# Will this change to a Trainium2 kernel pass its check?

The kernel runs 4 model parts in a row (aimv2, gmlpb, mamba370, rnnt) on the 8 cores of one Trainium2 chip. It is written with Tile and Bass and kept as a source tree under src/, which a build step joins into one file. The check builds it, runs it in the instruction-level simulator with the race detector on, and compares the outputs with a reference. The source before the change passes.

## The change

~~~diff
--- a/src/aimv2/front.py
+++ b/src/aimv2/front.py
@@ -126,5 +126,5 @@
             flips = [lambda sec, n=n, step=step: step(sec, self.s[n][:, 0:FREE], self.cs[n]) for n, step in enumerate(own)]
             self.rounds(SPLIT, ROWS + 2, Filler(flips))
 SPLIT = 8
-LAG = 3
+LAG = 2
 
--- a/src/common/stream.py
+++ b/src/common/stream.py
@@ -8,18 +8,39 @@
     def __init__(self, env):
         self.env = env
         self.sems = [env.tc.alloc_semaphore(f"load{n}") for n in range(RING)]
+        self.slots = [[env.tc.alloc_semaphore(f"piece{turn}{n}") for n in range(FLIGHT)] for turn in range(2)]
         self.count, self.gate = 0, None
     def hold(self, gate):
         self.gate = gate
+    def _begin(self, done):
+        section = self.env.tc.tile_critical(name=f"load{self.count}", done=done)
+        gate, self.count, self.gate = self.gate, self.count + 1, None
+        return section, gate
     def load(self, tile, *pairs):
-        env, sync, sem = self.env, self.env.nc.sync, self.sems[self.count % RING]
-        with env.tc.tile_critical(name=f"load{self.count}", done={(sem, 16 * len(pairs)): [tile]}):
-            if self.gate is not None:
-                sync.wait_ge(self.gate.sem, 1)
+        sync, sem = self.env.nc.sync, self.sems[self.count % RING]
+        section, gate = self._begin({(sem, 16 * len(pairs)): [tile]})
+        with section:
+            if gate is not None:
+                sync.wait_ge(gate.sem, 1)
             for out, in_ in pairs:
                 sync.dma_start(out=out, in_=in_).then_inc(sem, 16)
-        self.count, self.gate = self.count + 1, None
-        return tile
+    def load_gently(self, tile, pairs, flight=None):
+        sync, slots = self.env.nc.sync, self.slots[self.count % 2][: flight or FLIGHT]
+        counts = [len(range(n, len(pairs), len(slots))) for n in range(len(slots))]
+        section, gate = self._begin({(sem, 16 * n): [tile] for sem, n in zip(slots, counts) if n})
+        with section:
+            if gate is not None:
+                sync.wait_ge(gate.sem, 1)
+            for n, (out, in_) in enumerate(pairs):
+                sem, before = slots[n % len(slots)], n // len(slots)
+                if before:
+                    sync.wait_ge(sem, 16 * before)
+                sync.dma_start(out=out, in_=in_).then_inc(sem, 16)
+FLIGHT = 3
+def pieces(out, src, n):
+    k = out.shape[1]
+    edges = [k * i // n for i in range(n + 1)]
+    return [(out[:, lo:hi], src[:, lo:hi]) for lo, hi in zip(edges, edges[1:])]
 def tiles(ap, p=128):
     return ap.rearrange("(k p) m -> p k m", p=p)
 
--- a/src/gmlpb/weights.py
+++ b/src/gmlpb/weights.py
@@ -1,7 +1,7 @@
 from src.common import tokens
 from src.common.env import ALU, AXIS_X, BF16, F32
 from src.common.pe import flips, product
-from src.common.stream import tiles
+from src.common.stream import pieces, tiles
 from src.common.vectors import Columns, rows_of
 from src.gmlpb.config import DIM, FT, HALF, K, OWN, TOKENS, U, WIDE
 TILES = TOKENS // 128
@@ -17,7 +17,7 @@
     src = tiles(env.ins["gmlpb_w_in0"][:])
     if name == "out":
         w = env.keep("g.wout", [OWN, U, DIM], BF16)
-        env.stream.load(w, (w[:], tiles(env.ins["gmlpb_w_out0"][:], OWN)))
+        env.stream.load_gently(w, pieces(w[:], tiles(env.ins["gmlpb_w_out0"][:], OWN), 4))
     else:
         lo = {"side": HALF, "main": 0}[name]
         w = env.keep("g.w" + name, [128, K, HALF], BF16)
--- a/src/mamba370/weights.py
+++ b/src/mamba370/weights.py
@@ -1,7 +1,7 @@
 from concourse import bass
 from src.common.env import ACT, ALU, BF16, F32
 from src.common.pe import matmul
-from src.common.stream import tiles
+from src.common.stream import pieces, tiles
 from src.common.vectors import Columns, rows_of
 from src.mamba370.config import DIM, KJ, KO, OWN_HEADS, T, TAPS, UT, VAL, VT
 FOLDED = (("m.wu", "m.wue", UT * 128), ("m.wz", "m.wze", VAL), ("m.wdt", "m.wdte", OWN_HEADS))
@@ -38,7 +38,11 @@
 def load_out(env, half):
     n = KO // 2
     w = env.tile(f"m.wo{half}", [128, n, DIM], BF16)
-    env.stream.load(w, (w[:], tiles(env.ins["mamba370_w_o"][128 * n * half : 128 * n * (half + 1)])))
+    src = tiles(env.ins["mamba370_w_o"][128 * n * half : 128 * n * (half + 1)])
+    if half:
+        env.stream.load_gently(w, pieces(w[:], src, 8))
+    else:
+        env.stream.load(w, (w[:], src))
     env.kept.setdefault("m.wo", []).append(w)
 def diagonals(env):
     vec, table, ident = env["m.vec"], env["m.cols"], env["c.ident"]
--- a/src/rnnt/weights.py
+++ b/src/rnnt/weights.py
@@ -1,6 +1,6 @@
 from src.common.env import BF16
 from src.common.pe import flips
-from src.common.stream import tiles
+from src.common.stream import pieces, tiles
 from src.common.vectors import Columns, rows_of
 from src.rnnt.config import DIM, GATES, K, SEQS, U, UP
 BIAS = {"b_in": (0, GATES), "b_mup": (GATES, UP), "b_mdown": (GATES + UP, DIM), "b_o": (GATES + UP + DIM, DIM)}
@@ -23,5 +23,5 @@
     shapes = {"w_in": ("r.win", K, GATES), "w_back": ("r.wback", K, GATES), "w_o": ("r.wo", K, DIM), "w_mup": ("r.wup", K, UP), "w_mdown": ("r.wdown", U, DIM)}
     key, k, m = shapes[name]
     t = env.keep(key, [128, k, m], BF16)
-    env.stream.load(t, (t[:], tiles(env.ins["rnnt_" + name][:])))
+    env.stream.load_gently(t, pieces(t[:], tiles(env.ins["rnnt_" + name][:]), 8 if k > K else 4), 2 if name in ("w_mup", "w_mdown") else None)
 
--- a/src/schedule.py
+++ b/src/schedule.py
@@ -34,9 +34,9 @@
     norms.constants(env)
     consts.upper(env, 512)
     embed.columns(env)
-    loads.rows(env, 0, 4)
+    loads.rows(env, 0, 3)
     loads.qkv(env)
-    loads.rows(env, 4, 10)
+    loads.rows(env, 3, 10)
     loads.wo(env)
     loads.gate_up(env, 0, 0)
     loads.gate_up(env, 0, 1)
@@ -120,7 +120,7 @@
     for name in ("w_back", "w_in", "w_o"):
         rnnt_weights.load(env, name)
     gated.send(env["m.prod1"][:])
-    run_steps(env, "states", states + recur.opening(env) + mamba_weights.gain(env, 1), 3)
+    run_steps(env, "states", mamba_weights.gain(env, 1)[:5] + states + recur.opening(env), 3)
     arrived = Gate(env, "gated")
     leave.project(env, arrived)
     env.stream.hold(arrived)
~~~

## Review

The change splits loads into pieces counted on slot semaphores, alters LAG from 3 to 2, moves rows between load calls and reorders a step list. The question here is what src/schedule.py orders around these loads and steps.

~~~text
$ cat -n src/schedule.py | sed -n '1,80p'
1	from contextlib import ExitStack
2	from src.aimv2 import back, embed, emit, front, plan as aimv2_plan, weights as loads
3	from src.common import consts, norms
4	from src.common.arena import Arena, Buf
5	from src.common.env import Env
6	from src.common.filler import Filler
7	from src.common.section import Section
8	from src.common.store import Store
9	from src.common.stream import Gate, Stream
10	from src.common.warm import warm
11	from src.gmlpb import inner, outer, plan as gmlpb_plan, weights as gmlpb_weights
12	from src.mamba370 import core, enter, leave, mixer, plan as mamba_plan, weights as mamba_weights
13	from src.rnnt import head as rnnt_head, plan as rnnt_plan, recur, weights as rnnt_weights
14	STAGES = """a.embed a.attend a.wo a.f0 a.f1 a.f2 a.f3 a.down a.emit g.in g.pos g.out m.in m.proj m.ssm m.out r.in r.rec r.head end""".split()
15	SHARED = [
16	    Buf("c.ident", 256, "a.embed", "end"),
17	    Buf("c.ones", 256, "a.embed", "end"),
18	    Buf("c.upper", 1024, "a.embed", "end"),
19	    Buf("c.minus_half", 4, "a.embed", "end"),
20	    Buf("c.eps", 4, "a.embed", "end"),
21	]
22	BUFS = SHARED + aimv2_plan.BUFS + gmlpb_plan.BUFS + mamba_plan.BUFS + rnnt_plan.BUFS
23	BANKS = aimv2_plan.BANKS
24	def run(tc, ins, outs):
25	    with ExitStack() as stack:
26	        env = Env(tc, ins, outs, Arena(tc, stack, STAGES, BUFS, BANKS))
27	        stack.enter_context(tc.manual_schedule())
28	        env.stream = Stream(env)
29	        layers(env)
30	def layers(env):
31	    env.nc.scalar.preload_act_table_set("natural_log_exp_and_others")
32	    consts.identity(env)
33	    consts.ones(env)
34	    norms.constants(env)
35	    consts.upper(env, 512)
36	    embed.columns(env)
37	    loads.rows(env, 0, 4)
38	    loads.qkv(env)
39	    loads.rows(env, 4, 10)
40	    loads.wo(env)
41	    loads.gate_up(env, 0, 0)
42	    loads.gate_up(env, 0, 1)
43	    embed.own_rows(env)
44	    permute = gmlpb_weights.load_positions(env)
45	    loads.gate_up(env, 1, 0)
46	    own = embed.own_steps(env)
47	    loads.gate_up(env, 1, 1)
48	    vectors = gmlpb_weights.vectors(env)
49	    loads.gate_up(env, 2, 0)
50	    loads.gate_up(env, 2, 1)
51	    attention = front.Front(env)
52	    attention.emit_embed()
53	    heads = embed.exchange(env, 0)
54	    attention.emit(Filler(permute))
55	    heads.send(env["a.mix0"][:])
56	    heads = embed.exchange(env, 1)
57	    attention.emit_rest(own)
58	    loads.gate_up(env, 3, 0)
59	    loads.gate_up(env, 3, 1)
60	    heads.send(env["a.mix1"][:])
61	    env.whole_banks()
62	    arrived = Gate(env, "heads")
63	    back.project(env, arrived, [env["a.vec"].step])
64	    env.stream.hold(arrived)
65	    for c in (4, 5):
66	        loads.gate_up(env, c, 0)
67	        loads.gate_up(env, c, 1)
68	    mamba_weights.vectors(env)
69	    for n in range(4):
70	        loads.down(env, n)
71	    side = inner.exchange(env)
72	    sums = gmlpb_weights.sums(env)
73	    first = Filler(vectors, gmlpb_weights.positions(env), sums[:2])
74	    back.hidden(env, env["a.chunks"], 0, 12, first)
75	    mamba_weights.load(env)
76	    taps, shift = mamba_weights.diagonals(env), gmlpb_weights.shift(env)
77	    second = Filler(sums[2:], [env["m.vec"].step], taps[:6], shift[:1], taps[6:10], shift[1:2], taps[10:14], shift[2:], taps[14:])
78	    back.hidden(env, env["a.chunks"], 12, 22, second)
79	    folds = Filler(mamba_weights.fold(env))
80	    for name in ("side", "main"):
~~~

Open hazards: slot semaphores reused by count parity, empty pieces, gain steps cut at five. The step list of gain(env, 1) is cut with [:5], and pieces cuts the output weight along its second axis. How many steps does gain return, what do they read, and what shapes are set?

~~~text
$ cat -n src/mamba370/weights.py | sed -n '1,80p'
1	from concourse import bass
2	from src.common.env import ACT, ALU, BF16, F32
3	from src.common.pe import matmul
4	from src.common.stream import tiles
5	from src.common.vectors import Columns, rows_of
6	from src.mamba370.config import DIM, KJ, KO, OWN_HEADS, T, TAPS, UT, VAL, VT
7	FOLDED = (("m.wu", "m.wue", UT * 128), ("m.wz", "m.wze", VAL), ("m.wdt", "m.wdte", OWN_HEADS))
8	def vectors(env):
9	    nc, ins, pid = env.nc, env.ins, env.pid
10	    taps = ins["mamba370_taps"]
11	    parts = [("g_a", rows_of(ins["mamba370_g_a"][:])), ("g_o", rows_of(ins["mamba370_g_o"][:]))]
12	    for j in range(TAPS):
13	        parts.append((f"val{j}", taps[j, bass.ds(pid * VAL, VAL)].rearrange("(n p) -> n p", p=128)))
14	        parts.append((f"pg{j}", taps[j, 2048:2304].rearrange("(n p) -> n p", p=128)))
15	    env.kept["m.vec"] = Columns(env, "m.cols", parts)
16	    raw = env.keep("m.dtb", [OWN_HEADS, 2], BF16)
17	    nc.sync.dma_start(out=raw[:, 0:1], in_=ins["mamba370_dt_bias"][:].unsqueeze(1))
18	    raw = env.keep("m.araw", [128, OWN_HEADS], BF16)
19	    nc.sync.dma_start(out=raw[:], in_=ins["mamba370_a_log"][:].partition_broadcast(128))
20	    raw = env.keep("m.skipr", [2, VT], BF16)
21	    nc.sync.dma_start(out=raw[:], in_=ins["mamba370_skip"][:].rearrange("(f h) -> h f", h=2))
22	    ident = env.keep("m.id32", [OWN_HEADS, OWN_HEADS], F32)
23	    nc.gpsimd.memset(ident[:], 0.0)
24	    nc.gpsimd.affine_select(out=ident[:], in_=ident[:], pattern=[[-1, OWN_HEADS]], compare_op=ALU.not_equal, fill=1.0, base=0, channel_multiplier=1)
25	    half = env.keep("m.half", [2, 128], BF16)
26	    nc.gpsimd.memset(half[:], 1.0)
27	    nc.gpsimd.affine_select(out=half[:], in_=half[:], pattern=[[1, 128]], compare_op=ALU.is_ge, fill=0.0, base=0, channel_multiplier=-64)
28	    nc.gpsimd.affine_select(out=half[:], in_=half[:], pattern=[[-1, 128]], compare_op=ALU.is_ge, fill=0.0, base=63, channel_multiplier=64)
29	def load(env):
30	    ins, pid, cols = env.ins, env.pid, UT * 128
31	    wu = env.keep("m.wu", [128, 2 * KJ, cols], BF16)
32	    own = tiles(ins["mamba370_w_u"][:, bass.ds(pid * VAL, VAL)])
33	    env.stream.load(wu, (wu[:, :, 0:VAL], own), (wu[:, :, VAL:], tiles(ins["mamba370_w_u"][:, 2048:2304])))
34	    for key, name, n in (("m.wz", "w_z", VAL), ("m.wdt", "w_dt", OWN_HEADS)):
35	        w = env.keep(key, [128, 2 * KJ, n], BF16)
36	        env.stream.load(w, (w[:], tiles(ins["mamba370_" + name][:])))
37	    env.keep("m.conv", [128, UT, TAPS, 128], BF16)
38	def load_out(env, half):
39	    n = KO // 2
40	    w = env.tile(f"m.wo{half}", [128, n, DIM], BF16)
41	    env.stream.load(w, (w[:], tiles(env.ins["mamba370_w_o"][128 * n * half : 128 * n * (half + 1)])))
42	    env.kept.setdefault("m.wo", []).append(w)
43	def diagonals(env):
44	    vec, table, ident = env["m.vec"], env["m.cols"], env["c.ident"]
45	    half, out = env.keep("m.halfg", [128, 2 * KJ], F32), env["m.conv"]
46	    def halve(sec):
47	        sec.do("dve", [sec.cell(table)], [sec.cell(half)], "tensor_scalar", out=half[:], in0=vec["g_a"], scalar1=0.5, scalar2=None, op0=ALU.mult)
48	    def diagonal(sec, f, j):
49	        tap = vec[f"val{j}"][:, f : f + 1] if f < VT else vec[f"pg{j}"][:, f - VT : f - VT + 1]
50	        sec.do("dve", [sec.cell(ident), sec.cell(table)], [sec.part(out)], "tensor_scalar", out=out[:, f, j, :], in0=ident[:], scalar1=tap, scalar2=None, op0=ALU.mult)
51	    return [halve] + [lambda sec, f=f, j=j: diagonal(sec, f, j) for f in range(UT) for j in range(TAPS)]
52	def fold(env):
53	    table = env["m.cols"]
54	    tmps = [env.tile("m.wtmp", [128, UT * 128], F32) for _ in range(2)]
55	    outs = {dst: env.keep(dst, [128, KJ, n], BF16) for _, dst, n in FOLDED}
56	    def add(sec, src, dst, n, j):
57	        w, out, whole = env[src], outs[dst], tmps[j % 2]
58	        g, cg = (env["m.halfg"], sec.cell(env["m.halfg"])) if src == "m.wz" else (env["m.vec"]["g_a"], sec.cell(table))
59	        t = whole[:, 0:n]
60	        sec.do("dve", [sec.cell(w), cg], [sec.cell(whole)], "tensor_scalar", out=t, in0=w[:, KJ + j, :], scalar1=g[:, KJ + j : KJ + j + 1], scalar2=None, op0=ALU.mult)
61	        sec.do("dve", [sec.cell(w), sec.cell(whole)], [sec.part(out)], "scalar_tensor_tensor", out=out[:, j, :], in0=w[:, j, :], scalar=g[:, j : j + 1], in1=t, op0=ALU.mult, op1=ALU.add)
62	    return [lambda sec, a=a, b=b, n=n, j=j: add(sec, a, b, n, j) for a, b, n in FOLDED for j in range(KJ)]
63	def small(env):
64	    out, skips = env.keep("m.a", [128, OWN_HEADS], F32), env.keep("m.dskip", [128, VT, 128], BF16)
65	    raw, half, skip, ident = env["m.araw"], env["m.half"], env["m.skipr"], env["c.ident"]
66	    def step(sec):
67	        sec.do("act", [sec.cell(raw)], [sec.cell(out)], "activation", out=out[:], in_=raw[:], func=ACT.Exp)
68	        sec.do("dve", [], [sec.cell(out)], "tensor_scalar", out=out[:], in0=out[:], scalar1=-1.0, scalar2=None, op0=ALU.mult)
69	        ps, bank = env.banks[7], sec.bank(env.banks[7])
70	        sec.pe([sec.cell(half), sec.cell(skip)], [bank], [matmul(ps[:, 0:VT], half[:], skip[:], True, True)])
71	        for f in range(VT):
72	            sec.do("dve", [bank, sec.cell(ident)], [sec.cell(skips)], "tensor_scalar", out=skips[:, f, :], in0=ident[:], scalar1=ps[:, f : f + 1], scalar2=None, op0=ALU.mult)
73	    return [step]
74	def gain(env, half):
75	    table, g, n = env["m.cols"], env["m.vec"]["g_o"], KO // 2
76	    wo = env["m.wo"][half]
77	    def step(sec, k):
78	        col = g[:, n * half + k : n * half + k + 1]
79	        sec.do("dve", [sec.cell(table)], [sec.part(wo)], "tensor_scalar", out=wo[:, k, :], in0=wo[:, k, :], scalar1=col, scalar2=None, op0=ALU.mult)
80	    return [lambda sec, k=k: step(sec, k) for k in range(n)]
~~~

gain(env, 1) returns KO // 2 steps at line 80 of src/mamba370/weights.py, one per slice of the second output half. What is KO?

~~~text
$ grep -rnE . src/mamba370/config.py
1:TOKENS, HALF, DIM = 512, 512, 1024
2:HEADS, HEAD, STATE = 32, 64, 128
3:OWN_HEADS = HEADS // 8
4:VAL = OWN_HEADS * HEAD
5:VT = VAL // 128
6:UT = VT + 2
7:INNER = 2048
8:KJ = HALF // 128
9:KO = INNER // 128
10:T = TOKENS // 128
11:TAPS = 4
12:OWN = 64
13:PACK = TOKENS + sum(TOKENS - 128 * (r + 1) for r in range(T - 1))
~~~

Whether slices beyond the five kept gain steps matter depends on where the output weight is read. Does leave.project multiply by every slice of m.wo?

~~~text
$ cat -n src/mamba370/leave.py | sed -n '1,70p'
1	from src.common.env import ALU, BF16, F32
2	from src.common.norms import rstd_wide
3	from src.common.pe import flips, matmul
4	from src.common.section import Section
5	from src.mamba370.config import DIM, INNER, KJ, KO, OWN
6	NJ = DIM // 128
7	def tile(env, sec, j, f):
8	    wo, got, ps, n = env["m.wo"], env[f"m.got{f}"], env.banks[1 + j // KJ], KO // 2
9	    out = ps[:, OWN * (j % KJ) : OWN * (j % KJ + 1)]
10	    rows = [wo[(2 * r + f) // n][:, (2 * r + f) % n, 128 * j : 128 * (j + 1)] for r in range(8)]
11	    calls = [matmul(out, rows[r], got[:, r, :], j % KJ + f + r == 0, f == 1 and r == 7, check=False) for r in range(8)]
12	    sec.pe([sec.cell(got), *(sec.cell(w) for w in wo)], [sec.bank(ps)], calls)
13	def add(env, sec, half):
14	    rstd, x, y, ps = env["m.rstd"], env["g.yT"], env["m.yT"], env.banks[1 + half]
15	    t = env.tile("m.t", [128, KJ, OWN], F32)
16	    cols = ps[:, 0 : KJ * OWN].rearrange("p (j t) -> p j t", j=KJ)
17	    sec.do("dve", [sec.bank(ps), sec.cell(rstd)], [sec.cell(t)], "tensor_tensor", out=t[:], in0=cols, in1=rstd[:].unsqueeze(1).to_broadcast([128, KJ, OWN]), op=ALU.mult)
18	    sec.do("dve", [sec.cell(t), sec.cell(x)], [sec.cell(y)], "tensor_tensor", out=y[:, KJ * half : KJ * (half + 1), :], in0=t[:], in1=x[:, :, 0:OWN], op=ALU.add)
19	def project(env, gate):
20	    ones = env["c.ones"]
21	    env.keep("m.yT", [128, NJ, OWN], BF16)
22	    rstd = env.keep("m.rstd", [128, OWN], F32)
23	    with Section(env, "mleave") as sec:
24	        ps, bank = env.banks[0], sec.bank(env.banks[0])
25	        for f in range(2):
26	            got, sq = env[f"m.got{f}"], env.tile("m.sq", [128, 8, OWN], BF16)
27	            sec.do("dve", [sec.cell(got)], [sec.cell(sq)], "tensor_tensor", out=sq[:], in0=got[:], in1=got[:], op=ALU.mult)
28	            tile(env, sec, 0, f)
29	            sec.pe([sec.cell(sq), sec.cell(ones)], [bank], [matmul(ps[:, 0:OWN], ones[:], sq[:, r, :], f + r == 0, f == 1 and r == 7) for r in range(8)])
30	            if f:
31	                gate.open(sec, "pe")
32	                rstd_wide(env, sec, rstd[:], ps[:, 0:OWN], INNER, bank, sec.cell(rstd))
33	            for j in range(1, KJ):
34	                tile(env, sec, j, f)
35	        add(env, sec, 0)
36	def rest(env):
37	    y, ident, out = env["m.yT"], env["c.ident"], env.keep("m.y", [OWN, DIM], BF16)
38	    def rows(sec, half):
39	        ps, js = env.banks[1 + half], range(KJ * half, KJ * (half + 1))
40	        tr = ps[0:OWN].bitcast(BF16)[:, 0 : 128 * KJ].rearrange("p (j d) -> p j d", j=KJ)
41	        sec.pe([sec.cell(y), sec.cell(ident)], [sec.bank(ps)], flips([tr[:, j - js[0], :] for j in js], [y[:, j, :] for j in js], ident[:]))
42	        sec.do("act", [sec.bank(ps)], [sec.part(out)], "copy", out=out[:, 128 * js[0] : 128 * (js[0] + KJ)].rearrange("p (j d) -> p j d", j=KJ), in_=tr)
43	    halves = [lambda sec, j=j, f=f: tile(env, sec, j, f) for f in range(2) for j in range(KJ, NJ)]
44	    return [lambda sec: rows(sec, 0)] + halves + [lambda sec: add(env, sec, 1), lambda sec: rows(sec, 1)]
~~~

Dropped gain steps would matter unless another place applies them. Where else in src is gain, m.wo or g_o used?

~~~text
$ grep -rnE 'gain\(|m\.wo|g_o|m\.cols' src
src/schedule.py:104:    run_steps(env, "gain", mamba_weights.gain(env, 0), 9)
src/schedule.py:123:    run_steps(env, "states", states + recur.opening(env) + mamba_weights.gain(env, 1), 3)
src/mamba370/plan.py:13:    Buf("m.wo0", KO // 2 * DIM * 2, "a.down", "r.rec"),
src/mamba370/plan.py:14:    Buf("m.wo1", KO // 2 * DIM * 2, "g.out", "r.rec"),
src/mamba370/plan.py:15:    Buf("m.cols", 64 * 4, "a.f0", "m.out"),
src/mamba370/plan.py:16:    Buf("m.cols.raw", 256, "a.f0", "a.f3"),
src/mamba370/leave.py:8:    wo, got, ps, n = env["m.wo"], env[f"m.got{f}"], env.banks[1 + j // KJ], KO // 2
src/mamba370/weights.py:11:    parts = [("g_a", rows_of(ins["mamba370_g_a"][:])), ("g_o", rows_of(ins["mamba370_g_o"][:]))]
src/mamba370/weights.py:15:    env.kept["m.vec"] = Columns(env, "m.cols", parts)
src/mamba370/weights.py:40:    w = env.tile(f"m.wo{half}", [128, n, DIM], BF16)
src/mamba370/weights.py:42:    env.kept.setdefault("m.wo", []).append(w)
src/mamba370/weights.py:44:    vec, table, ident = env["m.vec"], env["m.cols"], env["c.ident"]
src/mamba370/weights.py:53:    table = env["m.cols"]
src/mamba370/weights.py:74:def gain(env, half):
src/mamba370/weights.py:75:    table, g, n = env["m.cols"], env["m.vec"]["g_o"], KO // 2
src/mamba370/weights.py:76:    wo = env["m.wo"][half]
~~~

In src/rnnt/weights.py the number of pieces depends on whether k is above K. What values do the rnnt constants have?

~~~text
$ grep -rnE . src/rnnt/config.py
1:DIM, GATES, UP = 512, 1536, 2048
2:STEPS, SEQS = 10, 6
3:ROWS = STEPS * SEQS
4:K = DIM // 128
5:G = GATES // 128
6:U = UP // 128
~~~

The number of pieces for w_out0 is four against its U axis. What value has U in gmlpb?

~~~text
$ grep -rnE . src/gmlpb/config.py
1:TOKENS, DIM, WIDE, HALF = 768, 512, 3072, 1536
2:K = DIM // 128
3:OWN = 96
4:FEAT = HALF // 8
5:FT = FEAT // OWN
6:U = HALF // OWN
7:SPLIT = 2
~~~

KO is 16, gain returns 8 steps, and [:5] leaves slices 5 to 7 of m.wo1 unscaled, while the printed pages show no other scaling. KO=16, U=16 in each relevant config and K=4 leave no empty piece. What do the docs say of done sections and semaphores?

~~~text
$ grep -rnE 'done=|tile_critical|semaphore race' docs
(library or docs, not printed)
~~~

Whether unscaled slices show depends on the inputs. How does reference.py draw mamba370_g_o?

~~~text
$ cat -n reference.py | sed -n '1,80p'
1	"""4 layers in a row; each one after the first takes a block of the output before it, and every output is returned.
2	1. One AIMv2-large layer on 1280 positions.
3	2. gMLP-B on 768 positions.
4	3. Mamba-2-370M (quadratic form) on 512 positions.
5	4. One RNN-T prediction LSTM over 10 steps of 48 sequences (rows are step by step).
6	"""
7	import jax
8	import jax.numpy as jnp
9	
10	kernel_name = "stack_aimv2_gmlpb_mamba370_rnnt"
11	
12	
13	def _draw(key, shape, scale, shift):
14	    return (shift + scale * jax.random.normal(key, shape, jnp.float32)).astype(jnp.bfloat16)
15	
16	
17	def setup_inputs():
18	    ks = jax.random.split(jax.random.key(0), 49)
19	    return {
20	        "aimv2_x": _draw(ks[0], (1280, 1024), 1.0, 0.0),
21	        "aimv2_g_a": _draw(ks[1], (1024,), 0.1, 1.0),
22	        "aimv2_w_q": _draw(ks[2], (1024, 1024), 0.040625, 0.0),
23	        "aimv2_w_k": _draw(ks[3], (1024, 1024), 0.040625, 0.0),
24	        "aimv2_w_v": _draw(ks[4], (1024, 1024), 0.03125, 0.0),
25	        "aimv2_w_o": _draw(ks[5], (1024, 1024), 0.0625, 0.0),
26	        "aimv2_g_m": _draw(ks[6], (1024,), 0.1, 1.0),
27	        "aimv2_w_gate": _draw(ks[7], (1024, 2816), 0.03125, 0.0),
28	        "aimv2_w_up": _draw(ks[8], (1024, 2816), 0.03125, 0.0),
29	        "aimv2_w_down": _draw(ks[9], (2816, 1024), 0.018844, 0.0),
30	        "gmlpb_g_a0": _draw(ks[12], (512,), 0.1, 1.0),
31	        "gmlpb_b_a0": _draw(ks[13], (512,), 0.1, 0.0),
32	        "gmlpb_w_in0": _draw(ks[14], (512, 3072), 0.044194, 0.0),
33	        "gmlpb_b_in0": _draw(ks[15], (3072,), 0.1, 0.0),
34	        "gmlpb_g_s0": _draw(ks[16], (1536,), 0.1, 1.0),
35	        "gmlpb_b_s0": _draw(ks[17], (1536,), 0.1, 0.0),
36	        "gmlpb_w_pos0": _draw(ks[18], (768, 768), 0.036084, 0.0),
37	        "gmlpb_b_pos0": _draw(ks[19], (768, 1), 0.1, 1.0),
38	        "gmlpb_w_out0": _draw(ks[20], (1536, 512), 0.025516, 0.0),
39	        "gmlpb_b_out0": _draw(ks[21], (512,), 0.1, 0.0),
40	        "mamba370_g_a": _draw(ks[24], (1024,), 0.1, 1.0),
41	        "mamba370_w_z": _draw(ks[25], (1024, 2048), 0.03125, 0.0),
42	        "mamba370_w_u": _draw(ks[26], (1024, 2304), 0.03125, 0.0),
43	        "mamba370_taps": _draw(ks[27], (4, 2304), 0.5, 0.0),
44	        "mamba370_dt_bias": _draw(ks[28], (32,), 0.3, -2.0),
45	        "mamba370_a_log": _draw(ks[29], (32,), 0.5, 0.0),
46	        "mamba370_skip": _draw(ks[30], (32,), 0.1, 1.0),
47	        "mamba370_w_dt": _draw(ks[31], (1024, 32), 0.015625, 0.0),
48	        "mamba370_g_o": _draw(ks[32], (2048,), 0.1, 1.0),
49	        "mamba370_w_o": _draw(ks[33], (2048, 1024), 0.022097, 0.0),
50	        "rnnt_w_in": _draw(ks[36], (512, 1536), 0.044194, 0.0),
51	        "rnnt_b_in": _draw(ks[37], (1536,), 0.1, 0.0),
52	        "rnnt_w_back": _draw(ks[38], (512, 1536), 0.044194, 0.0),
53	        "rnnt_h0": _draw(ks[39], (48, 512), 0.5, 0.0),
54	        "rnnt_w_o": _draw(ks[40], (512, 512), 0.088388, 0.0),
55	        "rnnt_b_o": _draw(ks[41], (512,), 0.1, 0.0),
56	        "rnnt_g_m": _draw(ks[42], (512,), 0.1, 1.0),
57	        "rnnt_b_m": _draw(ks[43], (512,), 0.1, 0.0),
58	        "rnnt_w_mup": _draw(ks[44], (512, 2048), 0.044194, 0.0),
59	        "rnnt_b_mup": _draw(ks[45], (2048,), 0.1, 0.0),
60	        "rnnt_w_mdown": _draw(ks[46], (2048, 512), 0.022097, 0.0),
61	        "rnnt_b_mdown": _draw(ks[47], (512,), 0.1, 0.0),
62	    }
63	
64	
65	def _rms(v, gain, eps):
66	    return v * jax.lax.rsqrt(jnp.mean(v * v, axis=-1, keepdims=True) + eps) * gain
67	
68	
69	def _ln(v, gain, bias, eps):
70	    c = v - jnp.mean(v, axis=-1, keepdims=True)
71	    return c * jax.lax.rsqrt(jnp.mean(c * c, axis=-1, keepdims=True) + eps) * gain + bias
72	
73	
74	def _aimv2(x, g_a, w_q, w_k, w_v, w_o, g_m, w_gate, w_up, w_down):
75	    x, g_a, w_q, w_k, w_v, w_o, g_m, w_gate, w_up, w_down = (a.astype(jnp.float32) for a in (x, g_a, w_q, w_k, w_v, w_o, g_m, w_gate, w_up, w_down))
76	    h = _rms(x, g_a, 1e-05)
77	    q = (h @ w_q).reshape(1280, 8, 1, 128)
78	    k = (h @ w_k).reshape(1280, 8, 128)
79	    val = (h @ w_v).reshape(1280, 8, 128)
80	    s = jnp.einsum("tkge,rke->kgtr", q, k) * 0.088388348
~~~

The grep in docs/ pointed to lines 135 to 160 of programming-models/02-tile.md on done values, counted from entry. When may a later section reuse a slot semaphore?

~~~text
$ cat -n docs/trainium-docs/programming-models/02-tile.md | sed -n '116,166p'
(library or docs, not printed)
~~~

mamba370_g_o is drawn as 1.0 plus 0.1 times a normal value, so it is not all ones. For a semaphore listed in done=, the Tile page says that Tile raises the wait_ge of the body itself by what the semaphore had counted on entry, and holds an increment back until the count of the section before is reached. Does the rest of reference.py show the Mamba output projection, the returned outputs and any tolerance?

~~~text
$ cat -n reference.py | sed -n '100,178p'
100	
101	def _mamba370(x, g_a, w_z, w_u, taps, dt_bias, a_log, skip, w_dt, g_o, w_o):
102	    x, g_a, w_z, w_u, taps, dt_bias, a_log, skip, w_dt, g_o, w_o = (a.astype(jnp.float32) for a in (x, g_a, w_z, w_u, taps, dt_bias, a_log, skip, w_dt, g_o, w_o))
103	    h = _rms(x, g_a, 1e-05)
104	    gate = h @ w_z
105	    u = h @ w_u
106	    wide = jnp.pad(u, ((3, 0), (0, 0)))
107	    u = sum(wide[j:j + 512, :] * taps[j] for j in range(4))
108	    u = jax.nn.silu(u)
109	    dt = jax.nn.softplus(h @ w_dt + dt_bias)
110	    run = jnp.cumsum(-jnp.exp(a_log) * dt, axis=0)
111	    val = u[:, :2048].reshape(512, 1, 32, 64)
112	    put = u[:, 2048:2176].reshape(512, 1, 128)
113	    get = u[:, 2176:].reshape(512, 1, 128)
114	    gap = jnp.arange(512)[:, None] - jnp.arange(512)[None, :]
115	    fade = jnp.exp(jnp.where(gap >= 0, run.T[:, :, None] - run.T[:, None, :], -jnp.inf)).reshape(1, 32, 512, 512)
116	    link = jnp.einsum("tgn,rgn->gtr", get, put)[:, None] * fade
117	    mix = jnp.einsum("ghtr,rghe->tghe", link, val * dt.reshape(512, 1, 32, 1)) + val * skip.reshape(1, 32, 1)
118	    mix = _rms(mix.reshape(512, 2048) * jax.nn.silu(gate), g_o, 1e-05)
119	    x = x + mix @ w_o
120	    return x.astype(jnp.bfloat16)
121	
122	
123	def _rnnt(x, w_in, b_in, w_back, h0, w_o, b_o, g_m, b_m, w_mup, b_mup, w_mdown, b_mdown):
124	    x, w_in, b_in, w_back, h0, w_o, b_o, g_m, b_m, w_mup, b_mup, w_mdown, b_mdown = (a.astype(jnp.float32) for a in (x, w_in, b_in, w_back, h0, w_o, b_o, g_m, b_m, w_mup, b_mup, w_mdown, b_mdown))
125	    drive = (x @ w_in + b_in).reshape(10, 48, 1536)
126	    state, trail = h0, []
127	    for i in range(10):
128	        back = state @ w_back
129	        r = jax.nn.sigmoid(drive[i][:, :512] + back[:, :512])
130	        z = jax.nn.sigmoid(drive[i][:, 512:1024] + back[:, 512:1024])
131	        state = z * state + (1.0 - z) * jnp.tanh(drive[i][:, 1024:] + r * back[:, 1024:])
132	        trail.append(state)
133	    x = x + jnp.concatenate(trail) @ w_o + b_o
134	    h = _ln(x, g_m, b_m, 1e-05)
135	    pre = h @ w_mup + b_mup
136	    hid = jnp.maximum(pre, 0.0)
137	    y = hid @ w_mdown + b_mdown
138	    x = x + y
139	    return x.astype(jnp.bfloat16)
140	
141	
142	def reference(aimv2_x, aimv2_g_a, aimv2_w_q, aimv2_w_k, aimv2_w_v, aimv2_w_o, aimv2_g_m, aimv2_w_gate, aimv2_w_up, aimv2_w_down, gmlpb_g_a0, gmlpb_b_a0, gmlpb_w_in0, gmlpb_b_in0, gmlpb_g_s0, gmlpb_b_s0, gmlpb_w_pos0, gmlpb_b_pos0, gmlpb_w_out0, gmlpb_b_out0, mamba370_g_a, mamba370_w_z, mamba370_w_u, mamba370_taps, mamba370_dt_bias, mamba370_a_log, mamba370_skip, mamba370_w_dt, mamba370_g_o, mamba370_w_o, rnnt_w_in, rnnt_b_in, rnnt_w_back, rnnt_h0, rnnt_w_o, rnnt_b_o, rnnt_g_m, rnnt_b_m, rnnt_w_mup, rnnt_b_mup, rnnt_w_mdown, rnnt_b_mdown):
143	    y0 = _aimv2(aimv2_x, aimv2_g_a, aimv2_w_q, aimv2_w_k, aimv2_w_v, aimv2_w_o, aimv2_g_m, aimv2_w_gate, aimv2_w_up, aimv2_w_down)
144	    y1 = _gmlpb(y0[:768, :512], gmlpb_g_a0, gmlpb_b_a0, gmlpb_w_in0, gmlpb_b_in0, gmlpb_g_s0, gmlpb_b_s0, gmlpb_w_pos0, gmlpb_b_pos0, gmlpb_w_out0, gmlpb_b_out0)
145	    y2 = _mamba370(jnp.concatenate([y1[:512, :], y1[:512, :512]], axis=1), mamba370_g_a, mamba370_w_z, mamba370_w_u, mamba370_taps, mamba370_dt_bias, mamba370_a_log, mamba370_skip, mamba370_w_dt, mamba370_g_o, mamba370_w_o)
146	    y3 = _rnnt(y2[:480, :512], rnnt_w_in, rnnt_b_in, rnnt_w_back, rnnt_h0, rnnt_w_o, rnnt_b_o, rnnt_g_m, rnnt_b_m, rnnt_w_mup, rnnt_b_mup, rnnt_w_mdown, rnnt_b_mdown)
147	    return y0, y1, y2, y3
~~~

Reference line 118 applies g_o over all 2048 columns; no tolerance showed. The five-step cut is the hazard that weighs most. Does the check report wrong values for the changed kernel?

## Verdict

1. The change splits loads into pieces, loads x row tile 3 after qkv, lowers LAG and moves the gain steps forward, cutting them with [:5].
2. Slots: for a semaphore listed in done=, as the slots are, the Tile page says that the wait_ge of the body gains the count at entry and that increments hold back until the section before has reached its count. Within load_gently each slot has at most one transfer in flight. This closes slot reuse.
3. Pieces: axes of 16 (gmlpb), 8 (m.wo1), 4 and 16 (rnnt) are cut into 4, 8, 4 and 8, so none is empty and the tile is covered.
4. Gain: KO = 2048 / 128 = 16, so gain returns 16 / 2 = 8 steps. [:5] drops slices 5 to 7 of m.wo1; the grep shows no other scaling. Over f = 0 and 1, leave.py line 10 takes every slice; g_o is 1 plus 0.1 times a normal draw. This fires: y2 likely differs beyond the unseen tolerance, and y3 inherits it.

Forecast: wrong values.

## The check

~~~text
tile_stack_aimv2_gmlpb_mamba370_rnnt.py: 41 modules, 1923 lines
Relative error of output 0 in the simulator: 3.250e-03
Relative error of output 1 in the simulator: 5.164e-03
Relative error of output 2 in the simulator: 2.761e-02
Relative error of output 3 in the simulator: 3.097e-02
E   AssertionError: relative error 2.761470e-02 > 2e-2 in output 2
E   assert 0.027614696996009484 < 0.02
1 failed
~~~

## Finding the cause

The answer is yes: output 2 has relative error 2.761e-02, above the limit 2e-2, while outputs 0 and 1 are at 3.250e-03 and 5.164e-03. Output 3 shows 3.097e-02. Does running all the gain steps bring outputs 2 and 3 below the limit?

The message names output 2, relative error 2.761e-02 against 2e-2. It is y2 of the Mamba layer. Line 80 of gain in src/mamba370/weights.py returns KO // 2 = 16 // 2 = 8 steps, each scaling one slice of m.wo1 by its column of g_o. Line 123 of src/schedule.py, as changed, keeps only gain(env, 1)[:5], so the steps for slices 5, 6 and 7 are built but never run; the grep for gain showed no further call on half 1. Over its calls with f = 0 and 1, tile in src/mamba370/leave.py, lines 10 and 11, multiplies with every slice, so three slices enter without g_o, which reference.py draws as 1 plus 0.1 times a normal value. Output 3 likely inherits the error, since reference line 146 takes y2 as its input.

~~~diff
--- a/src/schedule.py
+++ b/src/schedule.py
@@ -120,7 +120,7 @@
     for name in ("w_back", "w_in", "w_o"):
         rnnt_weights.load(env, name)
     gated.send(env["m.prod1"][:])
-    run_steps(env, "states", mamba_weights.gain(env, 1)[:5] + states + recur.opening(env), 3)
+    run_steps(env, "states", mamba_weights.gain(env, 1) + states + recur.opening(env), 3)
     arrived = Gate(env, "gated")
     leave.project(env, arrived)
     env.stream.hold(arrived)
~~~

The check will likely pass: all eight slices of m.wo1 are scaled before leave.project reads them, still ahead of states and opening, and the errors of outputs 2 and 3 likely fall below 2e-2, near those of outputs 0 and 1.

~~~text
tile_stack_aimv2_gmlpb_mamba370_rnnt.py: 41 modules, 1923 lines
Relative error of output 0 in the simulator: 3.250e-03
Relative error of output 1 in the simulator: 5.164e-03
Relative error of output 2 in the simulator: 6.905e-03
Relative error of output 3 in the simulator: 8.129e-03
1 passed
~~~

## Why

In src/mamba370/weights.py, gain returns KO // 2 = 16 // 2 = 8 steps, each multiplying one slice of its half of m.wo by a column of g_o. Line 123 of src/schedule.py, as changed, put the steps for m.wo1 first in "states" but kept gain(env, 1)[:5], so slices 5, 6 and 7 stayed unscaled, while the calls of tile in src/mamba370/leave.py with f = 0 and f = 1 together multiply with all eight. The check reported relative error 2.761e-02 in output 2, above 2e-2. With [:5] alone removed, it passed: output 2 fell to 6.905e-03 and output 3 to 8.129e-03. The list with five of eight gain steps for m.wo1 failed; the lists with all eight held, whether after the states and opening steps, as in the source before, or ahead of them.

Read before the verdict: src/schedule.py:1-80, src/mamba370/weights.py:1-80, src/mamba370/leave.py:1-70, reference.py:1-80, docs/trainium-docs/programming-models/02-tile.md:116-166, reference.py:100-178.
